# Will this change to a Trainium2 kernel pass its check?

The kernel runs 3 model parts in a row (qformer, siglip, santa) on the 8 cores of one Trainium2 chip. It is written with Tile and Bass and kept as a source tree under src/, which a build step joins into one file. The check builds it, runs it in the instruction-level simulator with the race detector on, and compares the outputs with a reference. The source before the change passes.

## The change

~~~diff
--- a/src/qformer/layer.py
+++ b/src/qformer/layer.py
@@ -126,22 +126,26 @@
         s.gate(delay=LEAVE)
         preload(s, kit.ACT.Gelu_apprx_tanh)
         close.residual_turned(s, rows, plan.b_co, plan.x1T)
-        columns = scalars.second_close(s, plan, 5), pack.turn(s, 2, "dve")
         for weights in (plan.w_co, plan.w_up):
             touch(s, 3, weights[:, 5, 0:384])
-        pace(s, 4, 3)
+        pace(s, 2, 3)
         def fill():
+            columns.append(scalars.second_close(s, plan, sums[1]))
+            columns.append(pack.turn(s, sums[0], "act"))
             for i, bank in enumerate(banks):
                 mlp.bias(s, plan, i, bank)
-            pace(s, 4, 3)
+            pace(s, 2, 3)
+            for engine in ("act", "dve"):
+                s.wait(engine, columns[0])
+        columns = []
         paired = close.pair(s, plan, plan.all2)
         projected = close.project(s, plan, rows, plan.all2, plan.w_co, paired)
         s.keep([paired, *projected], plan.all2)
         s.keep(projected, plan.w_co)
-        s.wait("pe", *columns)
         normed, _ = close.norm(s, plan, rows, (2, 3), projected, plan.x2T, plan.cols_c, fill)
         hid = [mlp.up(s, plan, i, bank, None if i else normed) for i, bank in enumerate(banks)]
         turned = [mlp.turn(s, plan, 0, spots[0], hid[0])]
+        s.wait("pe", *columns)
         mlp.residual(s, plan, sums)
         turned.append(mlp.turn(s, plan, 1, spots[1], hid[1]))
         for m in range(6):
--- a/src/santa/layer.py
+++ b/src/santa/layer.py
@@ -18,12 +18,11 @@
         merged = project.scale_kv(s, plan, pack)
         far = attention.start_scores(s, plan)
         project.start(s, plan, kept)
-        pace(s, 1, 3)
         arrived = project.arrive(s, plan, received)
         s.wait("pe", added, merged)
         sent = project.project(s, plan, arrived)
         s.keep([sent], plan.sent)
-        s.banks([sent], 2, 3)
+        s.banks([sent], 2)
         s.banks([kept], 7, 1)
         s.banks([far], 5, 6)
         s.keep([far], plan.own, plan.far)
@@ -56,7 +55,7 @@
         s.early("dve", plan.y2)
         close.residual(s, plan, x)
         touch(s, 2, plan.w_o[:, 15, :])
-        pace(s, 5, 2)
+        pace(s, 4, 2)
         done = close.project(s, plan)
         s.keep([done], plan.y2)
         s.banks([done], 1, 2)
--- a/src/santa/project.py
+++ b/src/santa/project.py
@@ -2,7 +2,7 @@
 from src.santa import config as c
 AGAIN = c.TILES - c.ONCE_TILES
 EARLY = 4
-FIRST = 6
+FIRST = 3
 Q, KV = slice(0, c.COLS), slice(c.COLS, c.COLS + 2 * c.THIN)
 def turn_kv(s, plan, bank):
     spots = s.kit.bf16(bank)[:, : 2 * c.THIN * c.TILES].rearrange("p (n i) -> p n i", n=c.THIN)
--- a/src/siglip/close.py
+++ b/src/siglip/close.py
@@ -5,9 +5,8 @@
 CHUNKS = rows.cuts(3)
 def first(s, plan, bank):
     return chain(s, s.kit.f32(bank)[:, 0:128], [(s.kit.consts.zeros[:, :128], plan.all_a[:, 7, :])])
-def residual(s, plan, banks, x, fill):
+def residual(s, plan, banks, x):
     rows.start(s, banks, s.kit.consts.ones, plan.b_o)
-    fill()
     rows.add(s, banks, s.kit.consts.eye, x, cols=[CHUNKS[i % 2] for i in range(3)])
 def project(s, plan, banks):
     marks = []
--- a/src/siglip/layer.py
+++ b/src/siglip/layer.py
@@ -12,7 +12,7 @@
         s.early("act", plan.xT[:, 5, :], cols=plan.b_mix[0][:, :])
         s.early("dve", plan.xT)
         added = weights.add(s, plan)
-        pace(s, 6, 0)
+        pace(s, 4, 0)
         s.wait("pe", added)
         touch(s, 0, plan.w_in[:, 0, 0, :])
         q_out, k_out, v_done, scored, gathered = attention.project(s, plan, received)
@@ -42,12 +42,12 @@
     with section(kit, "siglip_feed_forward") as s:
         s.gate(delay=LEAVE)
         preload(s, kit.ACT.Gelu_apprx_tanh)
-        close.residual(s, plan, rows, all_y0[:, 0, :], lambda: pace(s, 1, 1))
+        close.residual(s, plan, rows, all_y0[:, 0, :])
         touch(s, 1, plan.w_thin[:, 0:384])
-        pace(s, 6, 1)
+        pace(s, 2, 1)
         def fill():
             mlp.bias(s, plan, 0, banks[0])
-            pace(s, 4, 1)
+            pace(s, 3, 1)
         close.first(s, plan, 1)
         projected = close.project(s, plan, rows)
         kept, normed = close.norm(s, plan, rows, (1, 7, 5), projected, fill)
--- a/src/siglip/weights.py
+++ b/src/siglip/weights.py
@@ -1,7 +1,7 @@
 from src.common.matmul import ACT, ALU, chain, columns, copy
 from src.siglip import config as c
 AGAIN = c.TILES - c.ONCE_TILES
-FIRST = 6
+FIRST = 5
 def scale(s, plan):
     for t in (*range(c.ONCE_TILES, c.TILES), *range(AGAIN, c.ONCE_TILES)):
         out, more = plan.w_in[:, :, t % c.ONCE_TILES, :], {"scale": plan.pack.col("g_a", t)}
~~~

## Review

The diff moves second_close, pack.turn and a PE wait in src/qformer/layer.py and drops a bank from a list in src/santa/layer.py. What does the whole section of src/qformer/layer.py around line 126 hold, and where do sums, banks and spots come from?

~~~text
$ cat -n src/qformer/layer.py | sed -n '85,164p'
85	        scored = [cross.scores(s, plan, 0, SCORES[0], asked), cross.scores(s, plan, 1, SCORES[1], ())]
86	        first = source.value(s, plan, 1, VALUES[0])
87	        scored.append(cross.scores(s, plan, 2, SCORES[2], [back]))
88	        source.value(s, plan, 2, VALUES[1])
89	        second = source.value(s, plan, 3, VALUES[1])
90	        exps = [cross.soften(s, plan, 0, SCORES[0], scored[0])]
91	        out = [source.keep_values(s, plan, 0, VALUES[0], "act", first)]
92	        out.append(source.keep_values(s, plan, 2, VALUES[1], "act", second))
93	        exps.append(cross.soften(s, plan, 1, SCORES[1], scored[1]))
94	        turned = [cross.turn(s, plan, 0, (4,), cross.spread(s, plan, 0, exps[0]))]
95	        exps.append(cross.soften(s, plan, 2, SCORES[2], scored[2]))
96	        turned.append(cross.turn(s, plan, 1, (5,), cross.spread(s, plan, 1, exps[1])))
97	        turned = [turned[0]("dve"), turned[1]("act")]
98	        turned.append(cross.turn(s, plan, 2, (0, 1), cross.spread(s, plan, 2, exps[2]))("dve", "act"))
99	        s.keep([back, *out], plan.cv)
100	        s.banks(out[:1], VALUES[0])
101	        s.banks(out[1:], VALUES[1])
102	        s.banks([*turned[0], *turned[1]], 4, 5)
103	        s.banks(turned[2], 0, 1)
104	        s.banks(exps[2:], 6, 7)
105	        for h in range(3):
106	            s.keep(turned[h], plan.cpT[h])
107	        s.keep(scored[1:2], plan.cq_a, plan.ck_a)
108	        s.keep(scored[2:], plan.cq_b, plan.ck_b)
109	        s.rest(*plan.cp, *plan.soft.tensors, kit.consts.eye)
110	        s.rest(plan.x1T, plan.w_cq, plan.cols_a, plan.v_2, plan.w_cv, plan.memT)
111	    wires.swap("values", source.swap(plan, "values"))
112	def cross_attention(kit, plan, wires):
113	    with section(kit, "cross_attention") as s:
114	        marks = [cross.mix(s, plan, VALUES, h) for h in range(3)]
115	        mixed = selfattn.finish_mix(s, VALUES, marks, plan.cols_a[:, 16:18], plan.mix2)
116	        s.keep(mixed, plan.mix2)
117	        s.banks([mixed[0]], VALUES[0])
118	        s.banks([mixed[1]], VALUES[1])
119	        s.keep([marks[2]], plan.cv, *plan.cpT)
120	        s.rest(plan.cols_a)
121	    wires.push("mix2", lambda rank: [(half_mates(rank), plan.all2[:, rank // 2, :], plan.mix2[:, :])], 4)
122	def feed_forward(kit, plan, wires, stream, pack):
123	    consts, rows, sums, banks, spots = kit.consts, (0, 1), (4, 7), (5, 6), (0, 1)
124	    stream.batch("w_o a of siglip", kit.lines.opened + 1)
125	    with section(kit, "feed_forward") as s:
126	        s.gate(delay=LEAVE)
127	        preload(s, kit.ACT.Gelu_apprx_tanh)
128	        close.residual_turned(s, rows, plan.b_co, plan.x1T)
129	        columns = scalars.second_close(s, plan, 5), pack.turn(s, 2, "dve")
130	        for weights in (plan.w_co, plan.w_up):
131	            touch(s, 3, weights[:, 5, 0:384])
132	        pace(s, 4, 3)
133	        def fill():
134	            for i, bank in enumerate(banks):
135	                mlp.bias(s, plan, i, bank)
136	            pace(s, 4, 3)
137	        paired = close.pair(s, plan, plan.all2)
138	        projected = close.project(s, plan, rows, plan.all2, plan.w_co, paired)
139	        s.keep([paired, *projected], plan.all2)
140	        s.keep(projected, plan.w_co)
141	        s.wait("pe", *columns)
142	        normed, _ = close.norm(s, plan, rows, (2, 3), projected, plan.x2T, plan.cols_c, fill)
143	        hid = [mlp.up(s, plan, i, bank, None if i else normed) for i, bank in enumerate(banks)]
144	        turned = [mlp.turn(s, plan, 0, spots[0], hid[0])]
145	        mlp.residual(s, plan, sums)
146	        turned.append(mlp.turn(s, plan, 1, spots[1], hid[1]))
147	        for m in range(6):
148	            summed = mlp.down(s, plan, m, sums, turned[m // 3])
149	        out = mlp.finish(s, plan, sums, summed)
150	        s.keep(out, plan.part)
151	        s.banks([out[0]], 4)
152	        s.banks([out[1]], 7)
153	        s.banks(hid, *banks)
154	        s.banks(turned, *spots)
155	        s.banks(normed[-1:], 3)
156	        s.rest(plan.x1T, plan.x2T, plan.thirds, plan.xn, plan.w_up, plan.w_down, plan.hid, plan.b_co)
157	        s.rest(pack.cols, plan.cols_c, *plan.stats.tensors, consts.eye, consts.power, consts.eye4, consts.ones)
158	        s.keep([summed[1]], plan.hid_rows, plan.b_up)
159	        s.banks(normed[2:3], 2)
160	    wires.post("parts", [scatter(plan.parts[:, :], plan.part[:, :], "R (S r) n -> S (R r) n")])
161	def hand_over(kit, plan, wires, stream, next_plan):
162	    consts = kit.consts
163	    stream.batch("w_o b of siglip", kit.lines.opened + 1)
164	    with section(kit, "fold") as s:
~~~

Where are wait, keep, banks, early, gate, pace, touch, second_close and turn defined in src, so that the meaning of a section call can be read?

~~~text
$ grep -rnE 'def (wait|keep|banks|early|gate|pace|touch|second_close|turn|section|bias|residual|sums|preload|chain|norm|fill)\b' src
src/common/order.py:24:    def wait(self, engine, *marks):
src/common/order.py:33:    def early(self, engine, *tensors, cols=None):
src/common/order.py:44:    def gate(self, *marks, delay=0):
src/common/order.py:50:    def keep(self, marks, *tensors):
src/common/order.py:76:    def banks(self, marks, *numbers):
src/common/order.py:79:def section(kit, name):
src/common/consts.py:26:    def fill(self, s):
src/common/vectors.py:35:    def turn(self, s, bank, engine):
src/common/matmul.py:4:def chain(s, out, pairs, after=(), start=True, stop=True, each=None):
src/common/matmul.py:34:def preload(s, func, after=()):
src/common/matmul.py:48:def touch(s, bank, weights):
src/common/matmul.py:52:def pace(s, rounds, bank):
src/qformer/selfattn.py:8:def turn(s, plan):
src/qformer/cross.py:32:def turn(s, plan, h, banks, shared):
src/qformer/layer.py:56:        def fill():
src/qformer/layer.py:133:        def fill():
src/qformer/source.py:5:def turn(s, plan, m, bank, engine):
src/qformer/mlp.py:5:def residual(s, plan, banks):
src/qformer/mlp.py:9:def bias(s, plan, i, bank):
src/qformer/mlp.py:16:def turn(s, plan, i, bank, hid):
src/qformer/close.py:7:def residual(s, banks, bias, x):
src/qformer/close.py:34:def norm(s, plan, banks, turn_banks, projected, out, columns, fill, ahead=None):
src/qformer/scalars.py:9:def norm(gain, bias):
src/qformer/scalars.py:20:def second_close(s, plan, bank):
src/santa/close.py:3:def residual(s, plan, x):
src/santa/project.py:36:def bias(s, plan, pack, bank, cols, tiles):
src/siglip/layer.py:48:        def fill():
src/siglip/mlp.py:6:def residual(s, plan, banks, kept):
src/siglip/mlp.py:10:def bias(s, plan, i, bank):
src/siglip/mlp.py:17:def turn(s, plan, i, bank, hid):
src/siglip/close.py:8:def residual(s, plan, banks, x, fill):
src/siglip/close.py:18:def norm(s, plan, banks, turn_banks, projected, fill):
src/siglip/weights.py:16:def bias(s, plan, bank, tiles):
~~~

The feed_forward section (lines 122 to 159) shows sums (4, 7), banks (5, 6) and spots (0, 1); the section calls are defined in src/common/order.py. How do wait, early, keep, rest and banks record marks and apply them?

~~~text
$ cat -n src/common/order.py | sed -n '1,80p'
1	from contextlib import contextmanager
2	ENGINES = ("pe", "act", "dve", "pool")
3	RING = 8
4	LEAVE = 2400
5	VECTORS = 3
6	class Lines:
7	    def __init__(self, tc):
8	        names = [*ENGINES, *(f"load{k}" for k in range(RING)), *(f"vec{k}" for k in range(VECTORS))]
9	        self.semaphores = {name: tc.alloc_semaphore(name) for name in names}
10	        self.gate, self.opened = tc.alloc_semaphore("gate"), 0
11	def whole(tensor):
12	    return tensor[tuple(slice(None) for _ in tensor.shape)]
13	class Section:
14	    def __init__(self, kit, lines, done):
15	        self.kit, self.lines, self.done = kit, lines, done
16	        self.count, self.reached, self.first, self.fixed = {}, {}, None, {}
17	        self.asked, self.resting = set(), []
18	        self.engines = {"pe": kit.pe, "act": kit.act, "dve": kit.dve, "pool": kit.pool, "sp": kit.sp}
19	    def mark(self, line, ins, by=1):
20	        ins.then_inc(self.lines[line], by)
21	        self.count[line] = self.count.get(line, 0) + by
22	        self.first = self.first or (line, self.count[line])
23	        return line, self.count[line]
24	    def wait(self, engine, *marks):
25	        for mark in marks:
26	            line, n = mark
27	            if self.reached.get((engine, line), 0) < n:
28	                self.engines[engine].wait_ge(self.lines[line], n)
29	                self.reached[engine, line] = n
30	    def op(self, engine, after, call, *args, **kwargs):
31	        self.wait(engine, *after)
32	        return self.mark(engine, call(*args, **kwargs))
33	    def early(self, engine, *tensors, cols=None):
34	        for tensor in tensors:
35	            spot = tensor[(slice(0, 1),) * len(tensor.shape)]
36	            if engine == "act":
37	                zeros, more = self.kit.consts.zeros, {} if cols is None else {"bias": cols[0:1, :]}
38	                func = self.kit.ACT.Copy if cols is None else self.kit.ACT.Identity
39	                mark = self.op("act", (), self.kit.act.activation, spot, zeros[0:1, 0:1], func, **more)
40	                self.keep([mark], zeros)
41	            else:
42	                mark = self.op(engine, (), self.engines[engine].memset, spot, 0.0)
43	        self.wait(engine, mark)
44	    def gate(self, *marks, delay=0):
45	        self.wait("pool", *marks)
46	        lines = self.kit.lines
47	        self.kit.pool.nop(**({"cycle_cnt": delay} if delay else {})).then_inc(lines.gate, 1)
48	        lines.opened += 1
49	        return lines.opened
50	    def keep(self, marks, *tensors):
51	        for t in tensors:
52	            if id(t) in self.kit.fixed:
53	                self.fixed[id(t)] = t
54	        for mark in marks:
55	            self.asked.add(mark)
56	            self.list(mark, tensors)
57	    def list(self, mark, tensors):
58	        line, n = mark
59	        more = [whole(t) for t in tensors if id(t) not in self.fixed]
60	        self.done.setdefault((self.lines[line], n), []).extend(more)
61	    def rest(self, *tensors):
62	        self.keep((), *tensors)
63	        self.resting.extend(tensors)
64	    def close(self):
65	        kit, consts = self.kit, self.kit.consts
66	        ends = [mark for mark in self.count.items() if mark in self.asked]
67	        for line, _ in ends if self.resting else ():
68	            if line == "act":
69	                self.op("act", (), kit.act.activation, consts.spill[0:1, :], consts.zeros[0:1, 0:1], kit.ACT.Copy)
70	                self.rest(consts.spill, consts.zeros)
71	            elif line == "dve":
72	                self.op("dve", (), kit.dve.memset, consts.blank[:, :], 0.0)
73	                self.rest(consts.blank)
74	        for mark in self.count.items():
75	            self.list(mark, self.resting)
76	    def banks(self, marks, *numbers):
77	        self.keep(marks, *(self.kit.arena.banks[k] for k in numbers))
78	@contextmanager
79	def section(kit, name):
80	    done = {}
~~~

What do chain, touch and pace in src/common/matmul.py emit on the PE, and which bank do they write?

~~~text
$ cat -n src/common/matmul.py | sed -n '1,80p'
1	from concourse import mybir
2	ALU = mybir.AluOpType
3	ACT = mybir.ActivationFunctionType
4	def chain(s, out, pairs, after=(), start=True, stop=True, each=None):
5	    s.wait("pe", *after)
6	    last = len(pairs) - 1
7	    for i, (lhs_t, rhs) in enumerate(pairs):
8	        if each:
9	            s.wait("pe", each[i])
10	        ins = s.kit.pe.matmul(out, lhs_t, rhs, start=start and i == 0, stop=stop and i == last)
11	    return s.mark("pe", ins)
12	def flips(s, moves, after=(), base=0):
13	    s.wait("pe", *after)
14	    for out, in_ in moves:
15	        rows = slice(base, base + in_.shape[0])
16	        ins = s.kit.pe.transpose(out, in_, s.kit.consts.eye[rows, rows])
17	    return s.mark("pe", ins)
18	def columns(s, bank, pieces, out, after=()):
19	    kit = s.kit
20	    s.wait("pe", *after)
21	    for col, first, row in pieces:
22	        spot = kit.f32(bank)[first : first + row.shape[1], col : col + 1]
23	        ins = kit.pe.matmul(spot, row, kit.consts.ones[:, 0:1], start=True, stop=True)
24	    made = s.mark("pe", ins)
25	    parts, n = out.shape
26	    return lambda engine: copy(s, engine, out[:, :], kit.f32(bank)[:parts, :n], [made])
27	def add_col(s, engine, out, in_, col, after=(), scale=None):
28	    if engine == "act":
29	        return s.op("act", after, s.kit.act.activation, out, in_, ACT.Identity, bias=col)
30	    call = s.engines[engine].tensor_scalar
31	    if scale is None:
32	        return s.op(engine, after, call, out, in_, col, None, ALU.add)
33	    return s.op(engine, after, call, out, in_, col, scale, ALU.add, ALU.mult)
34	def preload(s, func, after=()):
35	    consts = s.kit.consts
36	    mark = s.op("act", after, s.kit.act.activation, consts.spill[:, :], consts.zeros[:, 0:1], func)
37	    s.keep([mark], consts.spill)
38	    if s.kit.fixed:
39	        s.keep([mark], consts.zeros)
40	    return mark
41	def warm(s, n, bank):
42	    zeros = s.kit.consts.zeros
43	    for _ in range(n):
44	        ins = s.kit.pe.matmul(s.kit.f32(bank), zeros[:, :128], zeros[:, :], start=True, stop=True)
45	    mark = s.mark("pe", ins)
46	    s.keep([mark], zeros)
47	    return mark
48	def touch(s, bank, weights):
49	    zeros, n = s.kit.consts.zeros, weights.shape[1]
50	    return chain(s, s.kit.f32(bank)[:, :n], [(zeros[:, :128], weights)])
51	PAUSE = 110
52	def pace(s, rounds, bank):
53	    kit, zeros = s.kit, s.kit.consts.zeros
54	    if s.count.get("pe"):
55	        s.wait("pe", ("pe", s.count["pe"]))
56	    kit.pe.nop(cycle_cnt=1)
57	    for k in range(rounds):
58	        ins = kit.pe.matmul(kit.f32(bank), zeros[:, :128], zeros[:, :], start=True, stop=True)
59	        if k < rounds - 1:
60	            kit.pe.nop(cycle_cnt=PAUSE)
61	    paced = s.mark("pe", ins)
62	    s.banks([paced], bank)
63	    s.keep([paced], zeros)
64	    return paced
65	def affine_col(s, engine, out, in_, gain, bias, after=()):
66	    if engine == "act":
67	        return s.op("act", after, s.kit.act.activation, out, in_, ACT.Identity, bias=bias, scale=gain)
68	    return s.op(engine, after, s.engines[engine].tensor_scalar, out, in_, gain, bias, ALU.mult, ALU.add)
69	def copy(s, engine, out, in_, after=(), scale=None):
70	    if scale is not None and engine != "act":
71	        return s.op(engine, after, s.engines[engine].tensor_scalar, out, in_, scale, None, ALU.mult)
72	    if engine == "act":
73	        return s.op("act", after, s.kit.act.activation, out, in_, ACT.Copy, scale=1.0 if scale is None else scale)
74	    return s.op(engine, after, s.engines[engine].tensor_copy, out, in_)
~~~

The qformer section passes its fill function to close.norm. What does close.norm do before and after fill, and which marks does it return, in src/qformer/close.py?

~~~text
$ cat -n src/qformer/close.py | sed -n '1,80p'
1	from src.common import rows
2	from src.common.matmul import affine_col, chain, copy, flips
3	from src.common.norm import normalize, shift, statistics
4	from src.qformer import config as c
5	K = c.TILES
6	CHUNKS = rows.cuts(2)
7	def residual(s, banks, bias, x):
8	    rows.start(s, banks, s.kit.consts.ones, bias)
9	    return rows.add(s, banks, s.kit.consts.eye, x)
10	def residual_turned(s, banks, bias, turned):
11	    rows.start(s, banks, s.kit.consts.ones, bias)
12	    for i, bank in enumerate(banks):
13	        mark = turn_back(s, rows.region(s.kit, bank), turned, s.kit.consts.eye, i)
14	    return mark
15	def turn_back(s, out, turned, eye, i, start=False):
16	    for t in range(K):
17	        pairs = [(turned[:, t, :], eye[:, 64 * i : 64 * i + 64])]
18	        mark = chain(s, out[:, t::K], pairs, start=start and t == 0, stop=False)
19	    return mark
20	def pair(s, plan, received):
21	    thirds = received[:, :, 128:192].rearrange("p (j h) n -> p h j n", h=2)
22	    for h in range(2):
23	        for q in range(2):
24	            at = slice(q * 64, (q + 1) * 64)
25	            mark = copy(s, "dve", plan.thirds[h * 64 : (h + 1) * 64, :, at], thirds[at, h, :, :])
26	    return mark
27	def project(s, plan, banks, received, w, paired):
28	    marks = []
29	    for bank, at in zip(banks, CHUNKS):
30	        out = rows.region(s.kit, bank)
31	        chain(s, out, [(received[:, g, 0:128], w[:, g, at]) for g in range(4)], start=False, stop=False)
32	        marks.append(chain(s, out, [(plan.thirds[:, j, :], w[:, 4 + j, at]) for j in range(2)], [paired], start=False))
33	    return marks
34	def norm(s, plan, banks, turn_banks, projected, out, columns, fill, ahead=None):
35	    kit, stats = s.kit, plan.stats.view(2, 128)
36	    chunks = [rows.region(kit, bank) for bank in banks]
37	    root, _ = statistics(s, stats, chunks, c.EPS, [[m] for m in projected])
38	    shifted = shift(s, stats, root)
39	    if ahead:
40	        ahead()
41	    ready = [
42	        normalize(s, "dve", stats, plan.xn[:, CHUNKS[0]], chunks[0], [root]),
43	        normalize(s, "act", stats, plan.xn[:, CHUNKS[1]], chunks[1], [shifted]),
44	    ]
45	    fill()
46	    marks = []
47	    for i, engine in enumerate(("dve", "act")):
48	        bank = kit.bf16(turn_banks[i])
49	        spots = [bank[:, t * 128 : (t + 1) * 128] for t in range(3)]
50	        flipped = flips(s, [(spots[t], plan.xn[:, 3 * i + t :: K]) for t in range(3)], ready)
51	        for t in range(3):
52	            k = slice(3 * i + t, 3 * i + t + 1)
53	            gain, bias = columns[:, k], columns[:, slice(K + k.start, K + k.stop)]
54	            marks.append(affine_col(s, engine, out[:, 3 * i + t, :], spots[t], gain, bias, [flipped]))
55	    return marks, ready
~~~

second_close is defined at line 20 of src/qformer/scalars.py. Which engines write and read its bank, and what mark does it return?

~~~text
$ cat -n src/qformer/scalars.py | sed -n '1,60p'
1	from src.common.matmul import columns
2	from src.qformer import config as c
3	def heads(*rows, at=0):
4	    pieces = []
5	    for i, row in enumerate(rows):
6	        third = row[:, 128:192]
7	        pieces += [(at + 2 * i, 0, row[:, 0:128]), (at + 2 * i + 1, 0, third), (at + 2 * i + 1, 64, third)]
8	    return pieces
9	def norm(gain, bias):
10	    return [(i * c.TILES + k, 0, row[:, k :: c.TILES]) for i, row in enumerate((gain, bias)) for k in range(c.TILES)]
11	def self_attention(s, plan, bank):
12	    done = columns(s, bank, heads(plan.b_q, plan.b_k, plan.b_v), plan.cols_self)("dve")
13	    s.keep([done], plan.b_q, plan.b_k, plan.b_v)
14	    return done
15	def first_close(s, plan, bank, after):
16	    rows = plan.b_ck, plan.b_cq, plan.b_cv
17	    done = columns(s, bank, [*norm(plan.g_a, plan.b_a), *heads(*rows, at=12)], plan.cols_a, [after])("act")
18	    s.keep([done], plan.g_a, plan.b_a, *rows, plan.cols_a)
19	    return done
20	def second_close(s, plan, bank):
21	    done = columns(s, bank, norm(plan.g_c, plan.b_c), plan.cols_c)("act")
22	    s.keep([done], plan.g_c, plan.b_c, plan.cols_c)
23	    return done
~~~

pack.turn is defined at line 35 of src/common/vectors.py. Which engine copies out of the bank, which tensor does it write, and what mark does it return?

~~~text
$ cat -n src/common/vectors.py | sed -n '1,70p'
1	from src.common.arena import F32
2	from src.common.matmul import copy, flips
3	class Pack:
4	    def __init__(self, kit, name, at, rows, wide):
5	        self.kit, self.row, n = kit, {}, 0
6	        for vector, count in rows.items():
7	            self.row[vector] = n
8	            n += count
9	        self.n, self.wide_row, self.wide_n = n, {}, sum(wide.values())
10	        for vector, count in wide.items():
11	            self.wide_row[vector] = sum(list(wide.values())[: len(self.wide_row)])
12	        self.rows = kit.place(f"{name}_rows", "vec", at, [n, 128])
13	        self.wide = kit.place(f"{name}_wide", "vec", at + 256, [self.wide_n, 3 * 128])
14	        count = n + 3 * self.wide_n
15	        self.cols = kit.place(f"{name}_cols", "vec", at + 1024, [128, count], F32)
16	        self.thin = kit.place(f"{name}_thin", "vec", at + 1024 + (4 * count + 31) // 32 * 32, [128, count])
17	    @staticmethod
18	    def size(rows, wide):
19	        n = rows + 3 * wide
20	        return 1024 + (4 * n + 31) // 32 * 32 + (2 * n + 31) // 32 * 32
21	    def load(self, vector, src, row=0, at=0):
22	        r = self.row[vector] + row
23	        rows, width = src.shape
24	        return self.rows, self.rows[r : r + rows, at : at + width], src
25	    def load_flat(self, vector, src):
26	        full = src.shape[0] // 128
27	        yield self.load(vector, src[: full * 128].rearrange("(a b) -> a b", b=128))
28	        if src.shape[0] % 128:
29	            yield self.load(vector, src[full * 128 :].unsqueeze(0), row=full)
30	    def load_wide(self, vector, src):
31	        r, rows = self.wide_row[vector], src.shape[0] // 384
32	        return self.wide, self.wide[r : r + rows, :], src.rearrange("(a b) -> a b", b=384)
33	    def clear(self, s):
34	        s.keep([s.op("pool", (), self.kit.pool.memset, self.rows[:, :], 0.0)], self.rows)
35	    def turn(self, s, bank, engine):
36	        n = self.wide_n
37	        turned = self.kit.bf16(bank)[:, : 3 * n + self.n]
38	        moves = [(turned[:, j * n : (j + 1) * n], self.wide[:, j::3]) for j in range(3)]
39	        flipped = flips(s, [*moves, (turned[:, 3 * n :], self.rows[:, :])])
40	        copy(s, engine, self.thin[:, :], turned, [flipped])
41	        done = copy(s, engine, self.cols[:, :], turned)
42	        s.keep([flipped], self.rows, self.wide)
43	        s.keep([done], self.cols, self.thin)
44	        return done
45	    def spot(self, vector, k):
46	        wide = vector in self.wide_row
47	        c = k % 3 * self.wide_n + self.wide_row[vector] + k // 3 if wide else 3 * self.wide_n + self.row[vector] + k
48	        return slice(c, c + 1)
49	    def col(self, vector, k=0, parts=slice(0, 128)):
50	        return self.cols[parts, self.spot(vector, k)]
51	    def thin_col(self, vector, k):
52	        return self.thin[:, self.spot(vector, k)]
~~~

The feed_forward section uses mlp.bias, mlp.residual, mlp.up and mlp.down. Which tensors and banks do they read and write in src/qformer/mlp.py, in particular on banks 4 and 7?

~~~text
$ cat -n src/qformer/mlp.py | sed -n '1,60p'
1	from src.common import rows
2	from src.common.matmul import ACT, chain, copy, flips
3	from src.qformer import config as c
4	from src.qformer.close import CHUNKS, turn_back
5	def residual(s, plan, banks):
6	    for i, bank in enumerate(banks):
7	        turn_back(s, rows.region(s.kit, bank), plan.x2T, s.kit.consts.eye4, i, start=True)
8	CUT = c.HIDDEN // 2
9	def bias(s, plan, i, bank):
10	    row = plan.b_up[:, i * CUT : (i + 1) * CUT]
11	    return chain(s, s.kit.f32(bank)[:, :CUT], [(s.kit.consts.ones[:, :128], row)], stop=False)
12	def up(s, plan, i, bank, each=None):
13	    out, cols = s.kit.f32(bank)[:, :CUT], slice(i * CUT, (i + 1) * CUT)
14	    done = chain(s, out, [(plan.x2T[:, t, :], plan.w_up[:, t, cols]) for t in range(c.TILES)], each=each, start=False)
15	    return s.op("act", [done], s.kit.act.activation, plan.hid_rows[:, cols], out, ACT.Gelu_apprx_tanh)
16	def turn(s, plan, i, bank, hid):
17	    spots = s.kit.bf16(bank)[:, :CUT]
18	    cut = lambda m: slice(m * 128, (m + 1) * 128)
19	    moves = [(spots[:, cut(k)], plan.hid_rows[:, cut(3 * i + k)]) for k in range(3)]
20	    out = plan.hid[:, 3 * i : 3 * i + 3, :].rearrange("p k n -> p (k n)")
21	    return copy(s, "dve", out, spots, [flips(s, moves, [hid])])
22	def down(s, plan, m, banks, hid):
23	    last = m == c.TILES - 1
24	    pairs = [(rows.region(s.kit, bank), plan.w_down[:, m, at]) for bank, at in zip(banks, CHUNKS)]
25	    return [chain(s, out, [(plan.hid[:, m, :], w)], [hid], start=False, stop=last) for out, w in pairs]
26	def finish(s, plan, banks, summed):
27	    return rows.evacuate(s, ("dve", "act"), banks, plan.part, summed)
~~~

The change alters FIRST in src/santa/project.py from 6 to 3. What do bias, start, arrive and project do there with the tiles?

~~~text
$ cat -n src/santa/project.py | sed -n '1,80p'
1	from src.common.matmul import ACT, ALU, chain, copy, flips
2	from src.santa import config as c
3	AGAIN = c.TILES - c.ONCE_TILES
4	EARLY = 4
5	FIRST = 6
6	Q, KV = slice(0, c.COLS), slice(c.COLS, c.COLS + 2 * c.THIN)
7	def turn_kv(s, plan, bank):
8	    spots = s.kit.bf16(bank)[:, : 2 * c.THIN * c.TILES].rearrange("p (n i) -> p n i", n=c.THIN)
9	    return flips(s, [(spots[:, n, :], plan.w_kv[:, n :: c.THIN]) for n in range(c.THIN)])
10	def join(s, plan, bank, turned):
11	    spots = s.kit.bf16(bank)[:, : 2 * c.THIN * c.TILES].rearrange("p (n i k) -> p k i n", i=2, k=c.TILES)
12	    return copy(s, "act", plan.w[:, :, KV].rearrange("p k (i n) -> p k i n", i=2), spots, [turned])
13	def gain(pack, t):
14	    return pack.col("g_a of santa", t)
15	def scale(s, plan, pack):
16	    for t in range(EARLY):
17	        mark = copy(s, "dve", plan.w_in[:, t, Q], plan.w[:, c.ONCE_TILES + t, Q], scale=gain(pack, c.ONCE_TILES + t))
18	    added = add(s, plan, pack, range(EARLY), [mark])
19	    for t in (*range(c.ONCE_TILES + EARLY, c.TILES), *range(AGAIN, c.ONCE_TILES)):
20	        out, more = plan.w_in[:, t % c.ONCE_TILES, Q], {"scale": gain(pack, t)}
21	        scaled = s.op("act", (), s.kit.act.activation, out, plan.w[:, t, Q], ACT.Identity, **more)
22	    return added, scaled
23	def add(s, plan, pack, tiles, after=()):
24	    s.wait("dve", *after)
25	    for t in tiles:
26	        out = plan.w_in[:, t, Q]
27	        mark = s.op("dve", (), s.kit.dve.scalar_tensor_tensor, out, plan.w[:, t, Q], gain(pack, t), out, ALU.mult, ALU.add)
28	    return mark
29	def scale_kv(s, plan, pack):
30	    dve, first = s.kit.dve, pack.spot("g_a of santa", 0).start
31	    gains = pack.cols[:, first : first + c.TILES].unsqueeze(2).to_broadcast([128, c.TILES, 2 * c.THIN])
32	    scaled = s.op("dve", (), dve.tensor_tensor, plan.kv_in[:, :, :], plan.w[:, :, KV], gains, ALU.mult)
33	    parts = plan.kv_in[:, :AGAIN, :], plan.kv_in[:, c.ONCE_TILES :, :]
34	    s.op("dve", [scaled], dve.tensor_tensor, plan.w_in[:, :AGAIN, KV], *parts, ALU.add)
35	    return copy(s, "dve", plan.w_in[:, AGAIN:, KV], plan.kv_in[:, AGAIN : c.ONCE_TILES, :])
36	def bias(s, plan, pack, bank, cols, tiles):
37	    out = s.kit.f32(bank)[0:1, cols]
38	    if 0 in tiles:
39	        chain(s, out, [(s.kit.consts.ones[:, 0:1], plan.b[:, cols])], stop=False)
40	    pairs = [(pack.thin_col("b_a of santa", t), plan.w[:, t, cols]) for t in tiles]
41	    return chain(s, out, pairs, start=False, stop=c.TILES - 1 in tiles)
42	def keep_bias(s, plan, bank, cols, after=()):
43	    return copy(s, "act", plan.b_in[:, cols], s.kit.f32(bank)[0:1, cols], after)
44	def start(s, plan, kept):
45	    out, n = s.kit.f32(2)[: c.ROWS, : KV.stop], c.ROWS
46	    s.op("pe", [kept], s.kit.pe.matmul, out, s.kit.consts.ones[:, :n], plan.b_in[:, :], start=True, stop=False)
47	def arrive(s, plan, received):
48	    grouped, marks = received[:, 0:6, :].rearrange("p R (k r) -> p k R r", k=c.ONCE_TILES), []
49	    for engine, tiles in (("dve", slice(0, 2)), ("dve", slice(2, 6)), ("act", slice(6, 9))):
50	        out = plan.xT[:, tiles, :].rearrange("p k (R r) -> p k R r", r=16)
51	        marks += [copy(s, engine, out, grouped[:, tiles, :, :])] * (tiles.stop - tiles.start)
52	    return marks
53	def project(s, plan, arrived):
54	    out = s.kit.f32(2)[: c.ROWS, : KV.stop]
55	    pairs = [(plan.xT[:, t, :], plan.w_in[:, t, :]) for t in range(c.ONCE_TILES)]
56	    done = chain(s, out, pairs, start=False, each=arrived)
57	    return copy(s, "dve", plan.sent[:, :], out, [done])
~~~

The change removes bank 3 from the banks call in src/santa/layer.py and a pace on that bank. Which marks own bank 3 in this section, and who uses bank 3 next?

~~~text
$ cat -n src/santa/layer.py | sed -n '1,80p'
1	from src.common.exchange import scatter
2	from src.common.matmul import pace, preload, touch, warm
3	from src.common.order import section
4	from src.santa import attention, close, project
5	def prepare(kit, plan):
6	    with section(kit, "santa_prepare") as s:
7	        s.keep([s.op("pool", (), kit.pool.memset, plan.q[:, :, :], 0.0)], plan.q)
8	def columns(kit, plan, wires, pack, received):
9	    with section(kit, "santa_project") as s:
10	        s.early("act", plan.xT[:, 6, :])
11	        s.early("dve", plan.xT)
12	        s.early("dve", plan.sent)
13	        biased = project.bias(s, plan, pack, 1, project.KV, range(16))
14	        project.keep_bias(s, plan, 7, project.Q)
15	        kept = project.keep_bias(s, plan, 1, project.KV, [biased])
16	        preload(s, kit.ACT.Exp)
17	        added = project.add(s, plan, pack, range(project.EARLY, project.AGAIN))
18	        merged = project.scale_kv(s, plan, pack)
19	        far = attention.start_scores(s, plan)
20	        project.start(s, plan, kept)
21	        pace(s, 1, 3)
22	        arrived = project.arrive(s, plan, received)
23	        s.wait("pe", added, merged)
24	        sent = project.project(s, plan, arrived)
25	        s.keep([sent], plan.sent)
26	        s.banks([sent], 2, 3)
27	        s.banks([kept], 7, 1)
28	        s.banks([far], 5, 6)
29	        s.keep([far], plan.own, plan.far)
30	        s.rest(received, plan.xT, plan.w, plan.w_in, plan.kv_in, plan.b, plan.b_in, pack.cols, pack.thin)
31	        s.rest(kit.consts.ones)
32	    wires.post("qkv", [scatter(plan.received[:, :, :], plan.sent[:, :], "R (S b) n -> S b R n")])
33	def attend(kit, plan, wires, stream):
34	    stream.batch("w_o of santa", kit.lines.opened + 1)
35	    with section(kit, "santa_attention") as s:
36	        s.gate()
37	        s.early("act", plan.k_row)
38	        s.early("dve", plan.q)
39	        turned = attention.turn_keys(s, plan, range(6), (0, 1, 7, 2, 3, 4))
40	        keys = [attention.keep_keys(s, plan, turned[n::2], engine)[-1] for n, engine in enumerate(("act", "dve"))]
41	        s.wait("pe", *keys)
42	        *ready, values = attention.spread(s, plan)
43	        warm(s, 1, 0)
44	        scored = attention.scores(s, plan, [*ready, *keys])
45	        exps, last, mixed = attention.attend(s, plan, scored, values)
46	        s.keep([mixed], plan.mix)
47	        s.banks([mixed], 0, 1, 3, 4)
48	        s.banks([exps[1]], 5, 6)
49	        s.banks(last[:1], 7)
50	        s.banks(last[1:], 2)
51	        s.rest(plan.received, plan.q, plan.k, plan.k_row, plan.kT, plan.v, plan.p, plan.pT)
52	        s.rest(*plan.soft.tensors, kit.consts.eye)
53	    wires.share("mix", plan.all_mix, plan.mix[:, :])
54	def finish(kit, plan, wires, x):
55	    with section(kit, "santa_close") as s:
56	        s.early("dve", plan.y2)
57	        close.residual(s, plan, x)
58	        touch(s, 2, plan.w_o[:, 15, :])
59	        pace(s, 5, 2)
60	        done = close.project(s, plan)
61	        s.keep([done], plan.y2)
62	        s.banks([done], 1, 2)
63	        s.rest(x, plan.all_mix, plan.w_o, plan.b_o, kit.consts.eye, kit.consts.ones)
64	    wires.to_first("y2", lambda rank: [(plan.all_y2[:, rank, :], plan.y2[:, :])])
65	def output(kit, plan):
66	    kit.sp.dma_start(kit.outs[2][:, :].rearrange("p (R n) -> p R n", R=8), plan.all_y2[:, :, :])
~~~

The lines of src/santa/project.py define FIRST but did not show its use, and the change also alters FIRST in src/siglip/weights.py. Where in src is FIRST used, and which tile ranges does it split?

~~~text
$ grep -rnE 'FIRST|weights\.bias|project\.bias|keep_bias' src
src/qformer/layer.py:9:FIRST = (6, 1)
src/qformer/layer.py:38:        started = close.residual(s, FIRST, plan.b_o, plan.x)
src/qformer/layer.py:43:        s.banks([started], *FIRST)
src/qformer/layer.py:54:        projected = close.project(s, plan, FIRST, plan.all1, plan.w_o, paired)
src/qformer/layer.py:59:        normed, read = close.norm(s, plan, FIRST, (0, 3), projected, plan.x1T, plan.cols_a, fill)
src/qformer/layer.py:69:        for mark, bank in zip(read, FIRST):
src/qformer/layer.py:167:        weights.bias(s, next_plan, 2, range(weights.FIRST))
src/qformer/layer.py:173:        biased = weights.bias(s, next_plan, 2, range(weights.FIRST, after.TILES))
src/qformer/layer.py:174:        kept = weights.keep_bias(s, next_plan, 2, biased)
src/santa/layer.py:13:        biased = project.bias(s, plan, pack, 1, project.KV, range(16))
src/santa/layer.py:14:        project.keep_bias(s, plan, 7, project.Q)
src/santa/layer.py:15:        kept = project.keep_bias(s, plan, 1, project.KV, [biased])
src/santa/project.py:5:FIRST = 6
src/santa/project.py:42:def keep_bias(s, plan, bank, cols, after=()):
src/siglip/layer.py:81:        project.bias(s, next_plan, plan.pack, 7, project.Q, range(project.FIRST))
src/siglip/layer.py:86:        biased = project.bias(s, next_plan, plan.pack, 7, project.Q, range(project.FIRST, after.TILES))
src/siglip/weights.py:4:FIRST = 6
src/siglip/weights.py:23:def keep_bias(s, plan, bank, done):
~~~

santa_project calls attention.start_scores and releases banks 5 and 6 with far. Which banks do start_scores and the later attention functions of src/santa/attention.py write?

~~~text
$ cat -n src/santa/attention.py | sed -n '1,80p'
1	from src.common.matmul import chain, copy, flips, warm
2	from src.common.softmax import expo, inverse, peak, share
3	from src.santa import config as c
4	LAST = slice(0, c.KEYS - 256)
5	NEW = slice(64, 64 + c.BLOCK)
6	def turn_keys(s, plan, pairs, banks):
7	    turned = []
8	    for m, number in zip(pairs, banks):
9	        bank = s.kit.bf16(number)[:, : 5 * 128]
10	        done = flips(s, [(bank[:, j * 128 : (j + 1) * 128], plan.k[:, m, j, :]) for j in range(5)])
11	        turned.append((m, bank.rearrange("p (j i n) -> p i n j", j=5, i=2), done))
12	    return turned
13	def keep_keys(s, plan, turned, engine):
14	    marks = []
15	    for m, bank, done in turned:
16	        for i in range(2):
17	            out = plan.kT[:, 2 * m + i, : c.PAST].rearrange("p (n j) -> p n j", j=5)
18	            mark = copy(s, engine, out, bank[:, i, :, :], [done])
19	        marks.append(mark)
20	    return marks
21	def spread(s, plan):
22	    kit, thin = s.kit, c.THIN
23	    part = lambda at: plan.received[:, :, c.COLS + at : c.COLS + at + thin]
24	    row = copy(s, "act", plan.k_row[:, :].rearrange("p (R n) -> p R n", R=8), part(0))
25	    values = part(thin).unsqueeze(1).to_broadcast([c.BLOCK, c.BLOCK, 8, thin])
26	    v_out = copy(s, "act", plan.v[NEW, :, 2, :].rearrange("p b (R n) -> p b R n", R=8), values)
27	    heads = kit.bf16(3)[:, : c.HEADS * c.BLOCK]
28	    own = [plan.received[:, g // 2, g % 2 * 128 : g % 2 * 128 + 128] for g in range(c.HEADS)]
29	    flipped = flips(s, [(heads[:, g * c.BLOCK : (g + 1) * c.BLOCK], query) for g, query in enumerate(own)])
30	    turned = kit.bf16(4)[:, : c.BLOCK]
31	    key = flips(s, [(turned, plan.k_row[:, :])], [row])
32	    by_pair = heads.rearrange("p (g m i) -> p i m g", g=c.HEADS, i=2)
33	    for i in range(2):
34	        q_out = copy(s, "dve", plan.q[:, i::2, 16 * i : 16 * i + 16], by_pair[:, i, :, :], [flipped], scale=c.SCALE)
35	    k_out = copy(s, "dve", plan.kT[:, :, c.PAST :], turned.unsqueeze(1).to_broadcast([128, c.BLOCK, c.BLOCK]), [key])
36	    return q_out, k_out, v_out
37	def regions(kit):
38	    return [kit.f32((5, 6)[m // 4])[m % 4 * 32 : m % 4 * 32 + 32, : c.KEYS] for m in range(6)]
39	def start_scores(s, plan):
40	    for m, out in enumerate(regions(s.kit)):
41	        mark = chain(s, out, [(plan.own[:, :], plan.far[:, m, :])], stop=False)
42	    return mark
43	def scores(s, plan, spread_marks):
44	    kit, marks = s.kit, []
45	    s.wait("pe", *spread_marks)
46	    for m, out in enumerate(regions(kit)):
47	        marks.append(chain(s, out, [(plan.q[:, b, :], plan.kT[:, b, :]) for b in (2 * m, 2 * m + 1)], start=False))
48	    return marks[3], marks[5]
49	def attend(s, plan, scored, values):
50	    kit, soft = s.kit, plan.soft
51	    parts = ((0, slice(0, 128), 7, "act"), (1, slice(0, 64), 2, "dve"))
52	    at = [kit.f32((5, 6)[n])[rows, : c.KEYS] for n, rows, *_ in parts]
53	    warm(s, 3, 0)
54	    tops = [peak(s, soft, slice(n, n + 1), at[n], [scored[n]], rows) for n, rows, *_ in parts]
55	    exps = [expo(s, soft, n, plan.p[rows, n, :], at[n], [tops[n]], rows=rows) for n, rows, *_ in parts]
56	    last = []
57	    for n, rows, bank, engine in parts:
58	        p, cols = plan.p[rows, n, :], slice(128 * n, 128 * n + rows.stop)
59	        turned = kit.bf16(bank)[:, : 3 * rows.stop].rearrange("p (j n) -> p j n", j=3)
60	        done = inverse(s, soft, slice(n, n + 1), [exps[n]], rows)
61	        shared = share(s, "dve", soft, n, p, [done], rows)
62	        moves = [(turned[:, j, :], p[:, j:256:2]) for j in range(2)]
63	        flipped = flips(s, [*moves, (turned[LAST, 2, :], p[:, 256 : c.KEYS])], [shared])
64	        copy(s, engine, plan.pT[:, 0:2, cols], turned[:, 0:2, :], [flipped])
65	        last.append(copy(s, engine, plan.pT[LAST, 2, cols], turned[LAST, 2, :]))
66	    out = kit.f32(0)[:, : 12 * 16]
67	    s.wait("pe", values)
68	    for b in range(c.BLOCK):
69	        s.wait("pe", last[b // 8])
70	        cols = slice(16 * b, 16 * b + 16)
71	        for j, rows in ((0, slice(0, 128)), (1, slice(0, 128)), (2, LAST)):
72	            ins = kit.pe.matmul(out[:, cols], plan.v[rows, b, j, :], plan.pT[rows, j, cols], start=j == 0, stop=j == 2)
73	    mixed = s.mark("pe", ins)
74	    return exps, last, copy(s, "dve", plan.mix[:, :], out, [mixed])
~~~

## Verdict

1. In feed_forward of qformer, second_close moves to bank 7 and pack.turn to bank 4 with act copies, both into fill. The PE wait on their marks moves behind mlp.up; pace rounds and both FIRST values shrink.
2. Banks 4 and 7: act reads them in the copies of second_close and pack.turn. mlp.residual overwrites them from the PE, and s.wait("pe", *columns) stands directly before it. pack.turn's last act mark covers its first copy. mlp.bias and mlp.up use banks 5 and 6, so the late wait leaves them untouched.
3. cols_c: act writes it in second_close, and the affines of close.norm on dve and act read it. fill ends with waits of both engines on columns[0], before those affines. The act copies need PE work that waits for nothing after them, so no cycle appears.
4. pack.turn now keeps pack.cols and pack.thin at the act mark, which follows both copies; s.rest also lists pack.cols at the last mark of each line.
5. santa_project: pace was the writer of bank 3. bias, start and start_scores use 1, 2, 5 and 6, and keep_bias reads 7, so dropping 3 from banks leaves no unlisted access.
6. FIRST in src/santa/project.py splits one accumulation in order: the range with tile 0 starts it with the matmul on plan.b, and the last tile stops it.
7. The heaviest risk, cols_c read too early, is closed by step 3.

Forecast: passes.

## The check

~~~text
tile_stack_qformer_siglip_santa.py: 41 modules, 2078 lines
Relative error of output 0 in the simulator: 4.844e-03
Relative error of output 1 in the simulator: 6.056e-03
Relative error of output 2 in the simulator: 6.831e-03
1 passed
~~~

## What the pass rests on

The check passed, with relative errors from 4.844e-03 to 6.831e-03. On the read lines, the dve wait in fill stands alone before the dve affines read plan.cols_c. Does the kernel fail when that dve wait alone is taken away?

In fill of feed_forward in src/qformer/layer.py, the dve wait on columns[0] orders the act copy that writes plan.cols_c before the three dve affines of close.norm that read it. Those affines otherwise wait for flipped on the PE, and the flips wait for ready, whose act mark is that of normalize, ahead of the act copy. Without the dve wait nothing in the body orders the write of plan.cols_c with the dve reads, so the race detector should report a data race on that tensor.

~~~diff
--- a/src/qformer/layer.py
+++ b/src/qformer/layer.py
@@ -135,7 +135,7 @@
             for i, bank in enumerate(banks):
                 mlp.bias(s, plan, i, bank)
             pace(s, 2, 3)
-            for engine in ("act", "dve"):
+            for engine in ("act",):
                 s.wait(engine, columns[0])
         columns = []
         paired = close.pair(s, plan, plan.all2)
~~~

The build should succeed and the simulator should stop with a RaceCondition on plan.cols_c, between the act write in second_close and a dve affine in close.norm of the qformer feed_forward.

~~~text
tile_stack_qformer_siglip_santa.py: 41 modules, 2078 lines
E   concourse.bass_interp.WorkerRaceCondition: Worker process crashed during simulation: 1 (exit code 1), 2 (exit code 1), 4 (exit code 1), 5 (exit code 1), 6 (exit code 1), 7 (exit code 1), 8 (exit code 1)
E   Worker 1 raised bass_rust.RaceCondition: Single-core race (core 0)
E   READ(timed_kernel/cols_c_177) without proper synchronization with prior op WRITE(timed_kernel/cols_c_177) which is Activation instruction #47, but this READ is only synchronized with Activation instructions through #46.
E   Prior Instruction I-1708 : ACT Activation wait:S[pe]>=84 out=[dt.float32@timed_kernel/cols_c_177_set:[[12, 128], [1, 12]]] in=[dt.float32@bank67_set+512:[[1024, 128], [1, 12]], 0, 1, 0] func=ActivationFunctionType.Copy  update:S[act]++1 layer=timed_kernel
E   Current Instruction I-1730 : DVE TensorScalarPtr wait:S[pe]>=89 out=[dt.bfloat16@timed_kernel/x2T_144_set:[[768, 128], [1, 128]]] in=[dt.bfloat16@bank2_set:[[1024, 128], [1, 128]], dt.float32@timed_kernel/cols_c_177_set:[[12, 128], [1, 1]], dt.float32@timed_kernel/cols_c_177_set+6:[[12, 128], [1, 1]]] op0=AluOpType.mult reverse0=False op1=AluOpType.add reverse1=False apply_transpose=False is_tensor_scalar_addr=False is_scalar_tensor_tensor=False is_tensor_tensor_scan=False negate_second_output=False  update:S[dve]++1 layer=timed_kernel
E   Prior WRITE AP: PhysicalAccessPattern(ap=[[12, 128], [1, 12]], offset=0, dtype=dt.float32, dynamic_ap_info=None, memref='timed_kernel/cols_c_177', memsetref='timed_kernel/cols_c_177_set', shape_register=None, bass_ap=None)
E   Current READ AP: PhysicalAccessPattern(ap=[[12, 128], [1, 1]], offset=0, dtype=dt.float32, dynamic_ap_info=None, memref='timed_kernel/cols_c_177', memsetref='timed_kernel/cols_c_177_set', shape_register=None, bass_ap=None)
E   Shadow view of prior WRITE:797
E   Shadow view of current READ:801
E   Prior Instruction Traceback:
E     File "test_sim_stack_qformer_siglip_santa.py", line 1161, in test_tile_stack_qformer_siglip_santa
E       _rtest()
E     File "test_sim_stack_qformer_siglip_santa.py", line 867, in test_tile_stack_qformer_siglip_santa
E       _ret = tile_stack_qformer_siglip_santa_kernel(tc, ins, outs)
E     File "src/main.py:6, in tile_stack_qformer_siglip_santa_kernel
E       schedule__run(tc, ins, outs)
E     File "src/schedule.py:46, in schedule__run
E       qformer_layer__feed_forward(kit, one, wires, stream, two.pack)
E     File "src/qformer/layer.py:145, in qformer_layer__feed_forward
E       normed, _ = qformer_close__norm(s, plan, rows, (2, 3), projected, plan.x2T, plan.cols_c, fill)
E     File "src/qformer/close.py:45, in qformer_close__norm
E       fill()
E     File "src/qformer/layer.py:133, in fill
E       columns.append(qformer_scalars__second_close(s, plan, sums[1]))
E     File "src/qformer/scalars.py:21, in qformer_scalars__second_close
E       done = common_matmul__columns(s, bank, qformer_scalars__norm(plan.g_c, plan.b_c), plan.cols_c)("act")
E     File "src/common/matmul.py:26, in <lambda>
E       return lambda engine: common_matmul__copy(s, engine, out[:, :], kit.f32(bank)[:parts, :n], [made])
E     File "src/common/matmul.py:73, in common_matmul__copy
E       return s.op("act", after, s.kit.act.activation, out, in_, common_matmul__ACT.Copy, scale=1.0 if scale is None else scale)
E     File "src/common/order.py:32, in op
E       return self.mark(engine, call(*args, **kwargs))
E   Current Instruction Traceback:
E     File "test_sim_stack_qformer_siglip_santa.py", line 1161, in test_tile_stack_qformer_siglip_santa
E       _rtest()
E     File "test_sim_stack_qformer_siglip_santa.py", line 867, in test_tile_stack_qformer_siglip_santa
E       _ret = tile_stack_qformer_siglip_santa_kernel(tc, ins, outs)
E     File "src/main.py:6, in tile_stack_qformer_siglip_santa_kernel
E       schedule__run(tc, ins, outs)
E     File "src/schedule.py:46, in schedule__run
...
E     File "src/common/order.py:32, in op
E       return self.mark(engine, call(*args, **kwargs))
E   caused by RuntimeError: in instruction I-1730: OpDebugInfo(OpDebugInfoData { op_name: None, tensorizer_id: None, filename: Some("tile_stack_qformer_siglip_santa.py"), lineno: Some(236), bass_funcname: Some("common_order__Section.op"), kernel_name: Some("test_tile_stack_qformer_siglip_santa:timed_kernel"), 
E   (The other workers' errors are in this exception's `raised`, and on stderr.)
1 failed
~~~

## Why

In src/qformer/layer.py, second_close now runs inside fill, where act copies bank 7 into plan.cols_c. The dve affines of close.norm read plan.cols_c after fill, so the dve wait on columns[0] at the end of fill orders that write before those reads. The run without this wait bears it out: a RaceCondition on cols_c, the DVE read synchronized with act only through #46 while the write is act #47. The runs do not isolate the PE wait before mlp.residual, the bank list of santa_project or the two FIRST values.

In the source before the change, a PE wait on columns ahead of the flips ordered the act write of cols_c before the dve affines; the version that passed had a dve wait instead, and with neither in place the kernel raced.

Read before the verdict: src/qformer/layer.py:85-164, src/common/order.py:1-80, src/common/matmul.py:1-80, src/qformer/close.py:1-80, src/qformer/scalars.py:1-60, src/common/vectors.py:1-70, src/qformer/mlp.py:1-60, src/santa/project.py:1-80, src/santa/layer.py:1-80, src/santa/attention.py:1-80.
